# Will this change to a Trainium2 kernel pass its check?

The kernel runs 3 model parts in a row (bertl, mixerl, mpt1b) on the 8 cores of one Trainium2 chip. It is written with Tile and Bass and kept as a source tree under src/, which a build step joins into one file. The check builds it, runs it in the instruction-level simulator with the race detector on, and compares the outputs with a reference. The source before the change passes.

## The change

~~~diff
--- a/src/bertl/attention.py
+++ b/src/bertl/attention.py
@@ -54,7 +54,6 @@
         s.ends(s.pe.last(), *(a[n] for n in ("wq", "wk", "wv", "xT0", "xT1")))
         k.max_banks = (7, 0, 6, 1, 2, 3, 4, 5, 0, 1)
         run(scores.maxima(k, 1, 1, 4))
-        k.stream.open()
         names = [f"x{j}" for j in range(10)] + [f"p{i}" for i in range(4)]
         names += ["ident", "ones", "vecs0", "cols0", "bias", "q0", "q1", "k0", "k1", "v", "bv", "nm", "part", "neg", "ls", "rec"]
         leave(k, names)
--- a/src/common/norms.py
+++ b/src/common/norms.py
@@ -1,4 +1,4 @@
-from src.common.ctx import ALU
+from src.common.ctx import ACT, ALU
 def half_stats(k, ln, h, src, *after):
     s = k.s
     s.dve.wait(*after)
@@ -18,11 +18,15 @@
     return line.mark(line.eng.tensor_scalar(out=out, in0=src, scalar1=mean, scalar2=r, op0=ALU.subtract, op1=ALU.mult))
 def affine16(k, out, t, src, mean, r, gain, bias, m, p):
     s, v = k.s, k.nc.vector
-    s.dve.wait(m)
-    s.dve.wait(s.dve.mark(v.tensor_scalar(out=t[0], in0=src, scalar1=mean, scalar2=None, op0=ALU.subtract)))
-    s.dve.wait(s.dve.mark(v.tensor_tensor(out=t[1], in0=t[0], in1=gain, op=ALU.mult)), p)
+    s.act.wait(m)
+    for n in range(2):
+        c = slice(512 * n, 512 * n + 512)
+        d = s.act.mark(k.nc.scalar.activation(out=t[0][:, c], in_=src[:, c], func=ACT.Identity, scale=-1.0, bias=mean))
+        s.dve.wait(d)
+        g = s.dve.mark(v.tensor_tensor(out=t[1][:, c], in0=t[0][:, c], in1=gain[:, c], op=ALU.mult))
+    s.dve.wait(g, p)
     s.dve.wait(s.dve.mark(v.tensor_scalar(out=t[0], in0=t[1], scalar1=r, scalar2=None, op0=ALU.mult)))
-    return s.dve.mark(v.tensor_tensor(out=out, in0=t[0], in1=bias, op=ALU.add))
+    return s.dve.mark(v.tensor_tensor(out=out, in0=bias, in1=t[0], op=ALU.subtract))
 def affine(k, line, out, t, src, mean, r, gain, bias, m=None, p=None):
     line.wait(m)
     m = line.mark(line.eng.scalar_tensor_tensor(out=t, in0=src, scalar=mean, in1=gain, op0=ALU.subtract, op1=ALU.mult))
--- a/src/common/output.py
+++ b/src/common/output.py
@@ -2,8 +2,8 @@
 Q = 16
 def buffers(k):
     return [k.nc.dram_tensor(f"every{i}", list(o.shape), BF, addr_space="Shared") for i, o in enumerate(k.outs[:2])]
-def gather_rows(link, dst, src):
-    return link.gather(dst, src, "R (j q) c -> S (j R q) c", q=Q)
+def gather_rows(link, dst, src, group=None):
+    return link.gather(dst, src, "R (j q) c -> S (j R q) c", group=group, q=Q)
 def store(k, out, src, act=False):
     with k.tc.If((k.pid_both if act else k.pid) == 0):
         (k.nc.scalar if act else k.nc.sync).dma_start(out=out, in_=src)
--- a/src/common/stream.py
+++ b/src/common/stream.py
@@ -31,13 +31,11 @@
         rows = src[:, c0 : c0 + m].rearrange("(k p) m -> p k m", p=128)
         step = max(1, 1024 // m)
         return [(tensor, tensor[:, i : i + step, :], rows[:, i : i + step, :]) for i in range(0, kt, step)]
-    def _load(self, pieces, ring, gate=0):
+    def _load(self, pieces, ring, gate=False):
         k, sems, counts, done = self.k, self.rings[ring], [0] * ring, {}
         with self._section(done):
             if gate:
-                if gate > self.gates:
-                    self.open()
-                k.nc.sync.wait_ge(self.gate_sem, gate)
+                self._gate()
             for r, (tensor, out, src) in zip(self._next(ring, len(pieces)), pieces):
                 if counts[r]:
                     k.nc.sync.wait_ge(sems[r], counts[r])
@@ -46,18 +44,18 @@
                 done.setdefault((sems[r], counts[r]), []).append(tensor[:])
     def weight(self, tensor, src, c0=0):
         self._load(self._pieces(tensor, src, c0), HEAD)
-    def open(self):
+    def _gate(self):
         self.gates += 1
         self.k.nc.tensor.nop().then_inc(self.gate_sem, 1)
+        self.k.nc.sync.wait_ge(self.gate_sem, self.gates)
     def turn(self):
         with self._section({}):
-            self.open()
-            self.k.nc.sync.wait_ge(self.gate_sem, self.gates)
+            self._gate()
     def later(self, weights, order=(0,) * 4):
         pieces = [iter(self._pieces(*w)) for w in weights]
         self.waiting += [next(pieces[i]) for i in order]
-    def drip(self, n=1, opened=False):
+    def drip(self, n=1):
         if n and self.waiting:
-            self._load(self.waiting[:n], DRIP, self.gates + (not opened))
+            self._load(self.waiting[:n], DRIP, True)
             del self.waiting[:n]
 
--- a/src/schedule.py
+++ b/src/schedule.py
@@ -52,8 +52,8 @@
     k.stream.drip(drips)
 def send_part(k, link, dst, src, group=None):
     link.scatter(k.a[dst][:], k.a[src][:], "R (S q) n -> S (R q) n", group=group, S=8)
-def rows_out(k, link, i, first, last, src):
-    output.gather_rows(link, k.every[i][128 * first : 128 * last, :], src)
+def rows_out(k, link, i, first, last, src, group=None):
+    output.gather_rows(link, k.every[i][128 * first : 128 * last, :], src, group)
 def store_tiles(k, i, first, last):
     out, src = (t[128 * first : 128 * last, :].rearrange("(a e) c -> e a c", e=16) for t in (k.outs[i], k.every[i]))
     output.store(k, out, src)
@@ -66,7 +66,6 @@
         k.pid = k.nc.sync.partition_id()
         k.pid_both = k.nc.partition_id([EngineType.SP, EngineType.Activation])
         link.scatter(a["recvA"][:], a["mixA"][:], "R p S t -> S p R t")
-        k.stream.drip(4, opened=True)
         residual.start_a(k)
         outproj.project_a(k)
         group_b(k, lambda k: outproj.flip(k, "A"))
@@ -92,7 +91,7 @@
         units(0, range(4))
         units(1, (0,))
         part(0)
-        units(1, (1,), 4)
+        units(1, (1,), 8)
         units(1, (2, 3))
         outproj.project_b(k)
         part(1)
@@ -102,12 +101,11 @@
         consts.columns(k, "vecs1", "cols1", 6)
         consts.selectors(k)
         residual.keep(k, "B")
-        units(2, (3,))
+        units(2, (3,), 4)
         units(3, (0,))
         part(2)
         part(3)
-        units(3, (1,), 4)
-        units(3, (2, 3))
+        units(3, (1, 2, 3))
         secondnorm.add_kept(k, "A")
         part(4)
         part(5)
@@ -126,7 +124,7 @@
 def third_link(k):
     a = k.a
     outs = (*(f"alln{c}" for c in range(4)), *(f"mrp{j}" for j in range(6)), *(f"rp{j}" for j in range(6, 10)), "palln0", "palln1")
-    with Link(k, "channels", 12, [*(a[n][:] for n in outs), k.every[0][768:1280, :], k.every[1][0:512, :]]) as link:
+    with Link(k, "channels", 11, [*(a[n][:] for n in outs), k.every[1][0:512, :]]) as link:
         behind = link.group(4)
         down(k, "wd", "hidB", 1, "part7", drips=4)
         for j in (6, 7):
@@ -187,12 +185,14 @@
         secondnorm.add_up(k, "B", [6, 7, 8, 9])
         k.stream.drip(2)
         secondnorm.second_norm(k, "B")
-        rows_out(k, link, 0, 6, 10, a["y0B"][:])
 def fourth_link(k):
     a = k.a
     assert not k.stream.waiting
     copies = ((i, j, j + 1) for i, j in (*((1, j) for j in range(4)), *((0, j) for j in range(4, 10)), (1, 4), (1, 5)))
-    with Link(k, "mpt", 15, [a[f"prp{i}"][:] for i in range(8)] + [k.every[1][512:768, :]] + [a[f"all_y2{p}{g}"][:] for p in "acb" for g in range(2)]) as link:
+    outs = [f"prp{i}" for i in range(8)] + [f"all_y2{p}{g}" for p in "acb" for g in range(2)]
+    with Link(k, "mpt", 15, [*(a[n][:] for n in outs), k.every[0][768:1280, :], k.every[1][512:768, :]]) as link:
+        rest = link.group(2)
+        rows_out(k, link, 0, 6, 10, a["y0B"][:], rest)
         halves = [a[f"palln{h}"] for h in range(2)]
         started = [mlp.begin(k, a["pwu00"], halves, m) for m in range(2)]
         for m in range(8):
@@ -200,7 +200,7 @@
             store_tiles(k, *next(copies))
             if m == 6:
                 finish.finish_last(k)
-                rows_out(k, link, 1, 4, 6, a["y1"][64:96])
+                rows_out(k, link, 1, 4, 6, a["y1"][64:96], rest)
         for i, (g, n) in enumerate(mpt1b.PIECES):
             if i < 4:
                 store_tiles(k, *next(copies))
~~~

## Review

The diff moves the gather of y0B rows for output 0 out of third_link into fourth_link, whose Link gets a group of 2. This look at src/schedule.py from the third_link hunk onward asks how each Link is used, which groups exist there and when every[0] is stored.

~~~text
$ cat -n src/schedule.py | sed -n '122,201p'
122	            up(k, "wu", "allxB", "hidB", m, "bertl", drips=4 * (m == 0))
123	        down(k, "wd", "hidB", 0, "part6")
124	        tokenmix.mix(k)
125	        link.scatter(a["ot"][:], a["o2"][:], "R (S q) j c -> S (j q) (R c)", hold=True, S=8, q=16)
126	def third_link(k):
127	    a = k.a
128	    outs = (*(f"alln{c}" for c in range(4)), *(f"mrp{j}" for j in range(6)), *(f"rp{j}" for j in range(6, 10)), "palln0", "palln1")
129	    with Link(k, "channels", 12, [*(a[n][:] for n in outs), k.every[0][768:1280, :], k.every[1][0:512, :]]) as link:
130	        behind = link.group(4)
131	        down(k, "wd", "hidB", 1, "part7", drips=4)
132	        for j in (6, 7):
133	            send_part(k, link, f"rp{j}", f"part{j}", behind)
134	        gain.fold(k, "cwu", "cols1", mixerl.COL["g_c0"], mixerl.COL["b_c0"], mixerl.COL["b_c0up"], 0)
135	        channelnorm.norm(k)
136	        down(k, "wd", "hidB", 2, "part8")
137	        warm(k, 4, 0)
138	        channelnorm.flip(k)
139	        for c in range(4):
140	            link.gather(a[f"alln{c}"][:], a[f"n1T{c}"][:], "R p k t -> S p R k t")
141	        channelnorm.keep(k)
142	        down(k, "wd", "hidB", 3, "part9")
143	        warm(k, 4, 0)
144	        for j in (8, 9):
145	            send_part(k, link, f"rp{j}", f"part{j}", behind)
146	        early = link.group(3)
147	        folds = iter(range(16))
148	        def unit(name, n_folds, drips=0):
149	            if isinstance(name, tuple):
150	                up(k, "cwu", f"alln{name[0]}", f"mhid{name[0]}", name[1], "mixerl", drips)
151	            else:
152	                c, at = layout.chunk(name)
153	                down(k, "cwd", f"mhid{c}", at, f"mpart{name}", drips)
154	                if name < 4:
155	                    send_part(k, link, f"mrp{name}", f"mpart{name}", early if name < 3 else None)
156	            for _ in range(n_folds):
157	                fold.fold(k, next(folds))
158	        for m in range(4):
159	            unit((0, m), 1)
160	        unit((1, 0), 1)
161	        unit(0, 1)
162	        for m in range(1, 4):
163	            unit((1, m), 1, drips=2 * (m % 2))
164	        for m in range(4):
165	            unit((2, m), 1, drips=2 * (m == 1))
166	        for j in range(1, 4):
167	            unit(j, 1)
168	        finish.add_kept(k)
169	        unit((3, 0), 0)
170	        finish.add_first(k)
171	        finish.finish_first(k, lambda *sums: norm.norm(k, *sums))
172	        k.stream.turn()
173	        for j in (0, 2):
174	            store_tiles(k, 0, j, j + 2)
175	        for m in range(1, 4):
176	            unit((3, m), 0)
177	        norm.flip(k)
178	        for h in range(2):
179	            link.gather(a[f"palln{h}"][:], a[f"pnT{h}"][:], "R p k t -> S p R k t")
180	        rows_out(k, link, 1, 0, 4, a["y1"][0:64])
181	        mpt1b_finish.odd_rows(k)
182	        last = link.group(2)
183	        for j in (4, 5):
184	            unit(j, 0)
185	            send_part(k, link, f"mrp{j}", f"mpart{j}", last)
186	        secondnorm.add_kept(k, "B")
187	        secondnorm.add_up(k, "B", [6, 7, 8, 9])
188	        k.stream.drip(2)
189	        secondnorm.second_norm(k, "B")
190	        rows_out(k, link, 0, 6, 10, a["y0B"][:])
191	def fourth_link(k):
192	    a = k.a
193	    assert not k.stream.waiting
194	    copies = ((i, j, j + 1) for i, j in (*((1, j) for j in range(4)), *((0, j) for j in range(4, 10)), (1, 4), (1, 5)))
195	    with Link(k, "mpt", 15, [a[f"prp{i}"][:] for i in range(8)] + [k.every[1][512:768, :]] + [a[f"all_y2{p}{g}"][:] for p in "acb" for g in range(2)]) as link:
196	        halves = [a[f"palln{h}"] for h in range(2)]
197	        started = [mlp.begin(k, a["pwu00"], halves, m) for m in range(2)]
198	        for m in range(8):
199	            mlp.up(k, a[f"pwu{m // 4}0"], halves, a["phid"], m, None, 0, wm=m % 4, begun=started[m] if m < 2 else None, q=mpt1b.Q)
200	            store_tiles(k, *next(copies))
201	            if m == 6:
~~~

The lines showed that third_link makes groups of 4, 3 and 2 and ends with the gather of y0B, and that fourth_link stores tiles of every through copies. The Link class was not shown. This look asks where Link, group, gather and scatter are defined and used.

~~~text
$ grep -rnE 'class Link|Link\(|def (group|gather|scatter|__enter__|__exit__)|\.group\(|\.gather\(|gather_rows|link\.done|import.*Link' src
src/bertl/attention.py:46:def group_a(k):
src/bertl/attention.py:70:def group_b(k, flip):
src/schedule.py:10:from src.common.exchange import Link
src/schedule.py:56:    output.gather_rows(link, k.every[i][128 * first : 128 * last, :], src)
src/schedule.py:62:    with Link(k, "attention", 6, [a[n][:] for n in ("recvA", "recvB", *(f"allxA{c}" for c in range(4)))]) as link:
src/schedule.py:74:            link.gather(a[f"allxA{c}"][:], a[f"x1TA{c}"][:], "R p k t -> S p R k t")
src/schedule.py:83:    with Link(k, "tokens", 8, [*outs, k.every[0][0:768, :]]) as link:
src/schedule.py:87:        early = link.group(4)
src/schedule.py:101:        link.gather(a["allxB"][:], a["x1TB"][:], "R p k t -> S p R k t")
src/schedule.py:129:    with Link(k, "channels", 12, [*(a[n][:] for n in outs), k.every[0][768:1280, :], k.every[1][0:512, :]]) as link:
src/schedule.py:130:        behind = link.group(4)
src/schedule.py:140:            link.gather(a[f"alln{c}"][:], a[f"n1T{c}"][:], "R p k t -> S p R k t")
src/schedule.py:146:        early = link.group(3)
src/schedule.py:179:            link.gather(a[f"palln{h}"][:], a[f"pnT{h}"][:], "R p k t -> S p R k t")
src/schedule.py:182:        last = link.group(2)
src/schedule.py:195:    with Link(k, "mpt", 15, [a[f"prp{i}"][:] for i in range(8)] + [k.every[1][512:768, :]] + [a[f"all_y2{p}{g}"][:] for p in "acb" for g in range(2)]) as link:
src/schedule.py:220:        link.gather(gathered, src, "R (b x) c -> S (R x) (b c)", x=16)
src/common/section.py:28:    def __enter__(self):
src/common/section.py:47:    def __exit__(self, *exc):
src/common/output.py:5:def gather_rows(link, dst, src):
src/common/output.py:6:    return link.gather(dst, src, "R (j q) c -> S (j R q) c", q=Q)
src/common/exchange.py:2:class Link:
src/common/exchange.py:6:    def __enter__(self):
src/common/exchange.py:10:    def __exit__(self, *exc):
src/common/exchange.py:13:    def group(self, n):
src/common/exchange.py:17:        group = group or self.group(1)
src/common/exchange.py:24:    def scatter(self, out, in_, pattern, hold=False, group=None, **sizes):
src/common/exchange.py:26:    def gather(self, out, in_, pattern, hold=False, group=None, **sizes):
~~~

The diff drops stream.drip(4, opened=True) from first_link, passes four more drips through units in second_link, and moves gating into _gate. This look asks where drip, later, turn, open, gates, gate_sem and affine16 are used over the whole of src/, so that stream positions and callers can be followed.

~~~text
$ grep -rnE 'drip|\.later\(|\.turn\(|\.open\(|gate|affine16|def weight|_section' src
src/mpt1b/loads.py:6:    k.stream.later([_up(k, 0, 0)])
src/mpt1b/loads.py:7:    k.stream.later([_up(k, 1, i) for i in range(2)], (0, 1) * 4)
src/mpt1b/loads.py:9:    k.stream.later([(k.a[f"pwd{i}"], k.ins["mpt1b_w_down"], 512 * i) for i in range(4)], (1, 1, 1, 1, 2, 2, 2, 2, 0, 3, 0, 3, 0, 0, 3, 3))
src/bertl/attention.py:57:        k.stream.open()
src/bertl/scores.py:28:    s.dve.wait(s.dve.mark(nc.vector.tensor_reduce(out=neg, in_=a["part"][:, tiles], axis=AX.X, op=ALU.max, negate=True)))
src/schedule.py:46:def up(k, w, x, hid, m, layer, drips=0):
src/schedule.py:49:    k.stream.drip(drips)
src/schedule.py:50:def down(k, w, hid, j, part, drips=0):
src/schedule.py:52:    k.stream.drip(drips)
src/schedule.py:69:        k.stream.drip(4, opened=True)
src/schedule.py:84:        def units(c, ms, drips=0):
src/schedule.py:86:                up(k, "wu", f"allxA{c}", f"hidA{c}", m, "bertl", drips)
src/schedule.py:122:            up(k, "wu", "allxB", "hidB", m, "bertl", drips=4 * (m == 0))
src/schedule.py:131:        down(k, "wd", "hidB", 1, "part7", drips=4)
src/schedule.py:148:        def unit(name, n_folds, drips=0):
src/schedule.py:150:                up(k, "cwu", f"alln{name[0]}", f"mhid{name[0]}", name[1], "mixerl", drips)
src/schedule.py:153:                down(k, "cwd", f"mhid{c}", at, f"mpart{name}", drips)
src/schedule.py:163:            unit((1, m), 1, drips=2 * (m % 2))
src/schedule.py:165:            unit((2, m), 1, drips=2 * (m == 1))
src/schedule.py:172:        k.stream.turn()
src/schedule.py:188:        k.stream.drip(2)
src/common/stream.py:8:        self.gate_sem, self.gates = k.tc.alloc_semaphore("gate"), 0
src/common/stream.py:13:    def _section(self, done):
src/common/stream.py:18:        with self._section({(sem, 16 * len(parts)): [tensor[:]]}):
src/common/stream.py:22:        with self._section({(self.soft, 16): [t[:] for t in tensors]}):
src/common/stream.py:26:        with self._section({(sem, 16 * len(pairs)): [t[:] for t, _ in pairs]}):
src/common/stream.py:34:    def _load(self, pieces, ring, gate=0):
src/common/stream.py:36:        with self._section(done):
src/common/stream.py:37:            if gate:
src/common/stream.py:38:                if gate > self.gates:
src/common/stream.py:39:                    self.open()
src/common/stream.py:40:                k.nc.sync.wait_ge(self.gate_sem, gate)
src/common/stream.py:47:    def weight(self, tensor, src, c0=0):
src/common/stream.py:50:        self.gates += 1
src/common/stream.py:51:        self.k.nc.tensor.nop().then_inc(self.gate_sem, 1)
src/common/stream.py:53:        with self._section({}):
src/common/stream.py:54:            self.open()
src/common/stream.py:55:            self.k.nc.sync.wait_ge(self.gate_sem, self.gates)
src/common/stream.py:59:    def drip(self, n=1, opened=False):
src/common/stream.py:61:            self._load(self.waiting[:n], DRIP, self.gates + (not opened))
(43 lines in all)
~~~

The first grep showed class Link in src/common/exchange.py with group at line 13 and gather at line 26; the second showed the gate code in src/common/stream.py but was cut before affine16. This look at src/common/exchange.py asks how count, groups and outs become semaphore waits.

~~~text
$ cat -n src/common/exchange.py | sed -n '1,60p'
1	from src.common import layout
2	class Link:
3	    def __init__(self, k, name, sends, outs):
4	        self.k, self.name, self.n = k, name, 0
5	        self.guard = k.tc.collective(replica_groups=layout.GROUPS, shared_outs=outs, sems=sends)
6	    def __enter__(self):
7	        self.cc = self.guard.__enter__()
8	        self.k.link = self
9	        return self
10	    def __exit__(self, *exc):
11	        assert exc[0] or self.n == len(self.cc.sems), (self.name, self.n)
12	        return self.guard.__exit__(*exc)
13	    def group(self, n):
14	        self.n += 1
15	        return Group(self.cc.sems[self.n - 1], n)
16	    def _send(self, out, in_, hold, group, **word):
17	        group = group or self.group(1)
18	        inc = self.cc.remote_dma_broadcast_einops(out, in_, remote_sem=group.sem, **word)
19	        if group.add(inc, [out]) and hold is not None:
20	            self.cc.wait_inc(group.sem, group.total, acquire=group.outs, block_collective=hold)
21	        return group
22	    def landed(self, group):
23	        self.cc.wait_inc(group.sem, group.total, acquire=group.outs, block_collective=True)
24	    def scatter(self, out, in_, pattern, hold=False, group=None, **sizes):
25	        return self._send(out, in_, hold, group, rearrange=pattern, sizes=sizes or None)
26	    def gather(self, out, in_, pattern, hold=False, group=None, **sizes):
27	        return self._send(out, in_, hold, group, repeat=pattern, sizes=sizes or None)
28	class Group:
29	    def __init__(self, sem, n):
30	        self.sem, self.left, self.total, self.outs = sem, n, 0, []
31	    def add(self, inc, outs):
32	        self.left -= 1
33	        self.total += inc
34	        self.outs += outs
35	        return self.left == 0
~~~

The grep pointed to src/common/stream.py as the only file with gate_sem, with lines 34-40 and 49-61 changed by the diff. This look asks which queue and section hold the waits.

~~~text
$ cat -n src/common/stream.py | sed -n '1,64p'
1	HEAD, DRIP = 12, 4
2	class Stream:
3	    def __init__(self, k):
4	        self.k, self.n, self.waiting = k, 0, []
5	        self.rings = {n: [k.tc.alloc_semaphore(f"load{n}_{i}") for i in range(n)] for n in (HEAD, DRIP)}
6	        self.turns = dict.fromkeys(self.rings, 0)
7	        self.soft = k.tc.alloc_semaphore("load_soft")
8	        self.gate_sem, self.gates = k.tc.alloc_semaphore("gate"), 0
9	    def _next(self, ring, n=1):
10	        at = self.turns[ring]
11	        self.turns[ring] += n
12	        return [(at + i) % ring for i in range(n)]
13	    def _section(self, done):
14	        self.n += 1
15	        return self.k.tc.tile_critical(name=f"load{self.n}", done=done)
16	    def load(self, tensor, parts, queue=None):
17	        sem = self.soft if queue is self.k.nc.gpsimd else self.rings[HEAD][self._next(HEAD)[0]]
18	        with self._section({(sem, 16 * len(parts)): [tensor[:]]}):
19	            for out, src in parts:
20	                (queue or self.k.nc.sync).dma_start(out=out, in_=src).then_inc(sem, 16)
21	    def indirect(self, tensors, start):
22	        with self._section({(self.soft, 16): [t[:] for t in tensors]}):
23	            start().then_inc(self.soft, 16)
24	    def rows(self, pairs):
25	        sem = self.rings[HEAD][self._next(HEAD)[0]]
26	        with self._section({(sem, 16 * len(pairs)): [t[:] for t, _ in pairs]}):
27	            for tensor, src in pairs:
28	                self.k.nc.sync.dma_start(out=tensor[0:1, :], in_=src[:].unsqueeze(0)).then_inc(sem, 16)
29	    def _pieces(self, tensor, src, c0=0):
30	        kt, m = tensor.shape[1], tensor.shape[2]
31	        rows = src[:, c0 : c0 + m].rearrange("(k p) m -> p k m", p=128)
32	        step = max(1, 1024 // m)
33	        return [(tensor, tensor[:, i : i + step, :], rows[:, i : i + step, :]) for i in range(0, kt, step)]
34	    def _load(self, pieces, ring, gate=0):
35	        k, sems, counts, done = self.k, self.rings[ring], [0] * ring, {}
36	        with self._section(done):
37	            if gate:
38	                if gate > self.gates:
39	                    self.open()
40	                k.nc.sync.wait_ge(self.gate_sem, gate)
41	            for r, (tensor, out, src) in zip(self._next(ring, len(pieces)), pieces):
42	                if counts[r]:
43	                    k.nc.sync.wait_ge(sems[r], counts[r])
44	                k.nc.sync.dma_start(out=out, in_=src).then_inc(sems[r], 16)
45	                counts[r] += 16
46	                done.setdefault((sems[r], counts[r]), []).append(tensor[:])
47	    def weight(self, tensor, src, c0=0):
48	        self._load(self._pieces(tensor, src, c0), HEAD)
49	    def open(self):
50	        self.gates += 1
51	        self.k.nc.tensor.nop().then_inc(self.gate_sem, 1)
52	    def turn(self):
53	        with self._section({}):
54	            self.open()
55	            self.k.nc.sync.wait_ge(self.gate_sem, self.gates)
56	    def later(self, weights, order=(0,) * 4):
57	        pieces = [iter(self._pieces(*w)) for w in weights]
58	        self.waiting += [next(pieces[i]) for i in order]
59	    def drip(self, n=1, opened=False):
60	        if n and self.waiting:
61	            self._load(self.waiting[:n], DRIP, self.gates + (not opened))
62	            del self.waiting[:n]
~~~

The earlier list was cut before affine16. The diff gives affine16 an ACT pass that reads src, mean and writes t[0] by halves. This look asks who calls affine16.

~~~text
$ grep -rnE 'affine16|half_stats|second_norm|y0B|y1TB|secondnorm|def rstd|negmean' src
src/mpt1b/norm.py:7:    marks = [norms.half_stats(k, ln, 0, banks[0], made[0])]
src/mpt1b/norm.py:8:    marks.append(norms.half_stats(k, ln, 1, banks[1], copy(1, made[1])))
src/bertl/secondnorm.py:26:def second_norm(k, g):
src/bertl/secondnorm.py:31:    with Section(k, "second_norm" + g) as s:
src/bertl/secondnorm.py:32:        marks = [norms.half_stats(k, ln, n, x[:, n, :]) for n in range(2)]
src/bertl/plan.py:13:    "y0B": (86016, (64, 1024), BF, 4, 5),
src/bertl/outproj.py:31:        marks.append(norms.half_stats(k, a[f"ln{i}"], n, x[n], m))
src/schedule.py:4:from src.bertl import outproj, residual, secondnorm
src/schedule.py:111:        secondnorm.add_kept(k, "A")
src/schedule.py:115:            secondnorm.add_up(k, "A", tiles)
src/schedule.py:116:        secondnorm.second_norm(k, "A")
src/schedule.py:186:        secondnorm.add_kept(k, "B")
src/schedule.py:187:        secondnorm.add_up(k, "B", [6, 7, 8, 9])
src/schedule.py:189:        secondnorm.second_norm(k, "B")
src/schedule.py:190:        rows_out(k, link, 0, 6, 10, a["y0B"][:])
src/common/norms.py:2:def half_stats(k, ln, h, src, *after):
src/common/norms.py:19:def affine16(k, out, t, src, mean, r, gain, bias, m, p):
src/mixerl/channelnorm.py:18:        marks = [norms.half_stats(k, ln, 0, pair[:96, 0, :], full[2])]
src/mixerl/channelnorm.py:19:        marks.append(norms.half_stats(k, ln, 1, pair[:96, 1, :], keep(1, full[3])))
src/mixerl/tokennorm.py:9:        marks = [norms.half_stats(k, ln, n, x[:, n * 512 : (n + 1) * 512]) for n in range(2)]
src/mixerl/tokennorm.py:11:        m = norms.affine16(k, a["h"][:], (t[:, :1024], t[:, 1024:]), x[:], mean, r, a["r_gt"][:], a["r_bt"][:], m, p)
~~~

exchange.py lines 16-21 showed that _send acquires a group's outs when the group's last member is added, not at an earlier member. The copies list in schedule.py line 194 has (0, 6) seventh, so its store at m == 6 stands before rest is filled: a read that may have lost its acquire. This look asks what mpt1b pieces follow in the remainder of fourth_link.

~~~text
$ cat -n src/schedule.py | sed -n '195,240p'
195	    with Link(k, "mpt", 15, [a[f"prp{i}"][:] for i in range(8)] + [k.every[1][512:768, :]] + [a[f"all_y2{p}{g}"][:] for p in "acb" for g in range(2)]) as link:
196	        halves = [a[f"palln{h}"] for h in range(2)]
197	        started = [mlp.begin(k, a["pwu00"], halves, m) for m in range(2)]
198	        for m in range(8):
199	            mlp.up(k, a[f"pwu{m // 4}0"], halves, a["phid"], m, None, 0, wm=m % 4, begun=started[m] if m < 2 else None, q=mpt1b.Q)
200	            store_tiles(k, *next(copies))
201	            if m == 6:
202	                finish.finish_last(k)
203	                rows_out(k, link, 1, 4, 6, a["y1"][64:96])
204	        for i, (g, n) in enumerate(mpt1b.PIECES):
205	            if i < 4:
206	                store_tiles(k, *next(copies))
207	            mlp.down(k, a[f"pwd{n}"], a["phid"], g, a[f"ppart{i}"])
208	            link.scatter(a[f"prp{i}"][:], a[f"ppart{i}"][:], "R (S x) n -> S (R x) n", S=8)
209	            if i >= mpt1b.LAG:
210	                finish_piece(k, link, i - mpt1b.LAG)
211	        for i in range(len(mpt1b.PIECES) - mpt1b.LAG, len(mpt1b.PIECES)):
212	            finish_piece(k, link, i)
213	def finish_piece(k, link, i):
214	    g, n = mpt1b.PIECES[i]
215	    part, cols = {0: (None, None), 1: ("a", slice(0, 1024)), 2: ("c", slice(1024, 1536)), 3: ("b", slice(1536, 2048))}[n]
216	    if part:
217	        mpt1b_finish.finish(k, g, part)
218	        first, gathered = 16 * mpt1b.PARTS[part][0], k.a[f"all_y2{part}{g}"][:]
219	        src = k.a[f"y2{part}{g}"][first : first + (cols.stop - cols.start) // 8]
220	        link.gather(gathered, src, "R (b x) c -> S (R x) (b c)", x=16)
221	        output.store(k, k.outs[2][128 * g : 128 * g + 128, cols], gathered, act=i in (5, 6))
~~~

The Link wraps k.tc.collective with shared_outs and wait_inc with acquire (exchange.py lines 5 and 20). What a read of a shared_outs region before its acquire does was not shown. This look asks where lib/concourse defines collective, shared_outs, wait_inc and acquire.

~~~text
$ grep -rnE 'shared_outs|def wait_inc|block_collective|acquire=' lib/concourse
(library or docs, not printed)
~~~

The grep showed src/mixerl/tokennorm.py line 11 as the one affine16 call, with t, x, mean, r, m and p. This look asks where t, x and mean of that call come from.

~~~text
$ cat -n src/mixerl/tokennorm.py | sed -n '1,30p'
1	from src.common import norms
2	from src.common.ctx import BF
3	from src.common.section import Section
4	from src.mixerl.config import EPS
5	def norm(k):
6	    a = k.a
7	    x, ln, t = a["y0A"], a["ln4"], a["t"][:96].bitcast(BF)
8	    with Section(k, "token_norm") as s:
9	        marks = [norms.half_stats(k, ln, n, x[:, n * 512 : (n + 1) * 512]) for n in range(2)]
10	        mean, r, m, p = norms.moments(k, ln, 96, EPS, *marks)
11	        m = norms.affine16(k, a["h"][:], (t[:, :1024], t[:, 1024:]), x[:], mean, r, a["r_gt"][:], a["r_bt"][:], m, p)
12	        s.makes(m, a["h"])
13	        s.ends(m, x, ln, a["t"], a["r_gt"], a["r_bt"])
~~~

The grep of lib/concourse did not show Tile's own rule for a read ahead of acquire: the listing was cut after users under lib/concourse/kernels, besides open_sends.py line 656. tokennorm.py line 8 puts affine16 inside one Section, whose ACT entry was not shown. This look asks what docs say on shared_outs and acquire.

~~~text
$ grep -rnE 'shared_outs|acquire|before the wait_inc|landed' docs
(library or docs, not printed)
~~~

The docs listing named shared_outs in programming-models/02-tile.md line 87 alone. It gave no rule for a read before acquire. This look asks where the library that implements collective handles shared_outs, acquire and reads of bytes still in flight.

~~~text
$ grep -rnE 'shared_outs:|acquire: |shared_outs (or|and|\))|for .* in .*(shared_outs|acquire)|(not|never|un|before it is |before .*)acquired|before (its|the|any) .*(acquire|wait_inc)|in_flight|unacquired' lib/concourse
(library or docs, not printed)
~~~

The grep pointed to lib/concourse/tile.py: shared_outs at lines 692, 2271 and 2329, and acquire at line 732 inside what is likely wait_inc; it printed no rule on early reads. This look asks whether acquire orders just the later users, and whether an earlier read is refused.

~~~text
$ cat -n lib/concourse/tile.py | sed -n '728,807p'
(library or docs, not printed)
~~~

The read of lib/concourse/tile.py lines 737-749 answered that acquire makes this core's later reads wait for arrivals; nothing there orders a read traced earlier, and no refusal of such a read was shown. The (0, 6) store precedes the acquire by trace order. What does the check report on the changed kernel?

## Verdict

1. The change moves the gather into every[0][768:1280] from the end of third_link into fourth_link and puts it in rest = link.group(2).
2. Before, it was a group of one: exchange.py lines 17-20 announced the wait with acquire at once, so every store in fourth_link was traced after it.
3. Now Group.add returns true for the second member, rows_out of y1, which stands in the m == 6 branch (schedule.py lines 201-203).
4. copies (line 194) yields (1,0) to (1,3), then (0,4), (0,5), (0,6). One is taken per m at line 200, so (0,6) is stored at m == 6 before that branch. It reads every[0][768:896], the first tile of the gather.
5. By tile.py lines 739-742, reads and writes of the acquired buffers that this core makes afterwards wait for the arrivals, as do its writes to an SBUF write block shared with them. The (0,6) read is traced earlier, so no wait on the arrivals orders it with the peers' writes. (0,7) onward come after. This fires, likely as a data race; a refusal at build remains open.
6. Link counts close: 12 to 11 loses one slot; 15 stays 8 scatters, 6 gathers and rest.
7. The stream gate closes as an equal open and wait (stream.py lines 37-40); drips stay 12 in the hunks. Earlier tenants of the last four drips' bytes were not read: open.
8. affine16 signs agree and DVE waits for each ACT half; Section's ACT entry was not read: open.

Forecast: data race.

## The check

~~~text
tile_stack_bertl_mixerl_mpt1b.py: 41 modules, 1515 lines
E   concourse.bass_interp.WorkerRaceCondition: Worker process crashed during simulation: 1 (exit code 1)
E   Worker 1 raised bass_rust.RaceCondition: Multi-core race on every0: prior op issued by core 1, current op issued by core 0 (detected on core 0)
E   READ(every0) without proper synchronization with prior op WRITE(every0) that updates collective_6_88 to 132, but this READ only waited on collective_6_88 >= 128. The current op is SDMA packets on HWDGE queue of SP (qSPDynamicHW) engines 0,1,2,3,4,5,6,7,8,9,10,11,12,13,14,15 (#101 on engine 0).
E   Prior Instruction I-2892 :  PL RemoteDMABroadcastHostgenTriggerAnt wait:S[monotonic_255]>=R[Pool_monotonic_255_cnt] out=[dt.bfloat16@every0_set+786432:[[1, 1], [1, 524288]]] in=[dt.bfloat16@timed_kernel/y0B_2856_set:[[1024, 64], [1, 1024]]] contiguous_bytes=2048 remote_sem=137 remote_sem_name=collective_6_88 local_sem_update=SyncUpdate(sync_type='semaphore', id=148, ant_name='DMAHOSTGEN2_88', update_mode='sem-add-imm', update_value=16, update_reg=None) src_stride_d=0 src_stride_i=4194304 src_stride_j=262144 dst_stride_s=32768 dst_stride_i=262144 dst_stride_j=2048 dim_i=4 dim_j=16 dst_shared=True cce=0 cce_dtype=0 replica_group_size=8 port_peer_only=False  layer=timed_kernel
E   Current Instruction I-3011 :  SP DMACopy wait:S[DMAHW2_88]>=16 out=[dt.bfloat16@out_0_set+786432:[[1024, 16], [16384, 8], [1, 1024]]] in=[dt.bfloat16@every0_set+786432:[[1024, 16], [16384, 8], [1, 1024]]] queue=qSPDynamicHW mode=Copy oob_is_err=True cce_op=AluOpType.bypass single_packet=False ant_dge_precooked=False  update:S[DMAHW2_88]+=16 layer=timed_kernel
E   Prior WRITE AP: PhysicalAccessPattern(ap=[[131072, 4], [1024, 16], [1, 1024]], offset=802816, dtype=dt.bfloat16, dynamic_ap_info=None, memref='every0', memsetref='every0_set', shape_register=None, bass_ap=None)
E   Current READ AP: PhysicalAccessPattern(ap=[[1024, 16], [16384, 8], [1, 1024]], offset=786432, dtype=dt.bfloat16, dynamic_ap_info=None, memref='every0', memsetref='every0_set', shape_register=None, bass_ap=None)
E   Shadow view of prior WRITE:1706
E   Shadow view of current READ:1789
E   Prior Instruction Traceback:
E     File "test_sim_stack_bertl_mixerl_mpt1b.py", line 1161, in test_tile_stack_bertl_mixerl_mpt1b
E       _rtest()
E     File "test_sim_stack_bertl_mixerl_mpt1b.py", line 867, in test_tile_stack_bertl_mixerl_mpt1b
E       _ret = tile_stack_bertl_mixerl_mpt1b_kernel(tc, ins, outs)
E     File "src/main.py:6, in tile_stack_bertl_mixerl_mpt1b_kernel
E       schedule__run(tc, ins, outs)
E     File "src/schedule.py:45, in schedule__run
E       schedule__fourth_link(k)
E     File "src/schedule.py:195, in schedule__fourth_link
E       schedule__rows_out(k, link, 0, 6, 10, a["y0B"][:], rest)
E     File "src/schedule.py:56, in schedule__rows_out
E       common_output__gather_rows(link, k.every[i][128 * first : 128 * last, :], src, group)
E     File "src/common/output.py:6, in common_output__gather_rows
E       return link.gather(dst, src, "R (j q) c -> S (j R q) c", group=group, q=common_output__Q)
E     File "src/common/exchange.py:27, in gather
E       return self._send(out, in_, hold, group, repeat=pattern, sizes=sizes or None)
E     File "src/common/exchange.py:18, in _send
E       inc = self.cc.remote_dma_broadcast_einops(out, in_, remote_sem=group.sem, **word)
E     File "concourse/tile.py", line 989, in remote_dma_broadcast_einops
E     File "concourse/bass.py", line 830, in remote_dma_broadcast_einops
E   Current Instruction Traceback:
E     File "test_sim_stack_bertl_mixerl_mpt1b.py", line 1161, in test_tile_stack_bertl_mixerl_mpt1b
E       _rtest()
E     File "test_sim_stack_bertl_mixerl_mpt1b.py", line 867, in test_tile_stack_bertl_mixerl_mpt1b
E       _ret = tile_stack_bertl_mixerl_mpt1b_kernel(tc, ins, outs)
E     File "src/main.py:6, in tile_stack_bertl_mixerl_mpt1b_kernel
E       schedule__run(tc, ins, outs)
E     File "src/schedule.py:45, in schedule__run
...
E       common_output__store(k, out, src)
E     File "src/common/output.py:9, in common_output__store
E       (k.nc.scalar if act else k.nc.sync).dma_start(out=out, in_=src)
E   caused by RuntimeError: in instruction I-3011: OpDebugInfo(OpDebugInfoData { op_name: None, tensorizer_id: None, filename: Some("tile_stack_bertl_mixerl_mpt1b.py"), lineno: Some(984), bass_funcname: Some("common_output__store"), kernel_name: Some("test_tile_stack_bertl_mixerl_mpt1b:timed_kernel"), 
1 failed
~~~

## Finding the cause

The check reported a race on every0: the store of tile 6 read it ahead of the acquire. The y0B gather now runs in fourth_link, and the earlier grep showed plan.py line 13 placing y0B with numbers 4 and 5. This look asks which tiles lie over its bytes.

~~~text
$ cat -n src/bertl/plan.py | sed -n '1,60p'
1	from src.common.ctx import BF, F32
2	from src.common.layout import CHUNKS
3	PLAN = {
4	    "part": (4384, (128, 10, 2, 2), F32, 0, 1),
5	    "bv": (4544, (128, 128), BF, 0, 0),
6	    "neg": (4800, (128, 10, 2), F32, 0, 0),
7	    "wo": (34816, (128, 8, 1024), BF, 0, 2),
8	    "hidB": (38912, (128, 4, 4, 128), BF, 3, 3),
9	    "wu": (51200, (128, 8, 512), BF, 0, 3),
10	    "wd": (59392, (128, 4, 1024), BF, 0, 3),
11	    "recvA": (86016, (128, 8, 96), BF, 0, 1),
12	    "recvB": (87552, (128, 8, 64), BF, 0, 2),
13	    "y0B": (86016, (64, 1024), BF, 4, 5),
14	    "allxB": (100864, (128, 8, 8, 64), BF, 0, 3),
15	    "xT0": (129536, (128, 8, 640), BF, 0, 0),
16	    "xT1": (139776, (128, 8, 640), BF, 0, 0),
17	    "s": (133632, (128, 1024), F32, 1, 3),
18	    "t": (137728, (128, 1024), F32, 1, 3),
19	    "s2": (141824, (128, 1024), F32, 1, 4),
20	    "t2": (170496, (128, 1024), F32, 2, 4),
21	    "wq": (150016, (128, 8, 128), BF, 0, 0),
22	    "wk": (152064, (128, 8, 128), BF, 0, 0),
23	    "wv": (154112, (128, 8, 128), BF, 0, 0),
24	    "q0": (156160, (128, 1280), BF, 0, 1),
25	    "q1": (158720, (128, 1280), BF, 0, 1),
26	    "k0": (161280, (128, 1280), BF, 0, 1),
27	    "k1": (163840, (128, 1280), BF, 0, 1),
28	    "v": (168960, (128, 10, 256), BF, 0, 1),
29	    "nm": (174080, (128, 10, 128), BF, 0, 1),
30	    "mixA": (176640, (128, 8, 96), BF, 0, 1),
31	    "mixB": (178176, (128, 8, 64), BF, 0, 1),
32	    "xbB": (187904, (64, 1024), F32, 0, 2),
33	    "xoA": (202240, (96, 1024), BF, 0, 1),
34	    "xoB": (204288, (64, 1024), BF, 0, 1),
35	    "nrmB": (192000, (64, 1024), BF, 1, 2),
36	    "nrmA": (196096, (96, 1024), BF, 1, 2),
37	    "r_bab": (198144, (96, 1024), F32, 0, 2),
38	    "x1TB": (202240, (128, 8, 64), BF, 2, 2),
39	    "y0A": (209408, (96, 1024), BF, 2, 4),
40	}
41	for _i, _n in enumerate(("bo", "ga", "ba", "gm", "bm", "bd")):
42	    PLAN["r_" + _n] = (67584 + 2048 * _i, (96, 1024), BF, 0, 4 if _n in ("gm", "bm") else 2)
43	for _i, (_a, _b) in enumerate(CHUNKS):
44	    PLAN[f"x1TA{_i}"] = (206336 + 256 * _a, (128, 8, 16 * (_b - _a)), BF, 1, 1)
45	    PLAN[f"allxA{_i}"] = (88576 + 2048 * _a, (128, 8, 8, 16 * (_b - _a)), BF, 0, 2)
46	    PLAN[f"hidA{_i}"] = (203264 + 1024 * _a, (128, 4, _b - _a, 128), BF, 2, 2)
47	for _i in range(4):
48	    PLAN[f"p{_i}"] = (109056 + 2048 * _i, (128, 2, 512), BF, 1, 1)
49	PLAN["ls"] = (117248, (128, 512), F32, 1, 1)
50	PLAN["rec"] = (119296, (128, 512), F32, 1, 1)
51	for _j in range(10):
52	    PLAN[f"x{_j}"] = (109056 + 2048 * _j, (128, 1024), BF, 0, 0)
53	for _j in range(6):
54	    PLAN[f"part{_j}"] = (109056 + 2048 * _j, (128, 1024), BF, 2, 3)
55	    PLAN[f"rp{_j}"] = (121344 + 2048 * _j, (128, 1024), BF, 1, 3)
56	for _j in range(4):
57	    PLAN[f"part{6 + _j}"] = (43008 + 2048 * _j, (128, 1024), BF, 3, 4)
58	    PLAN[f"rp{6 + _j}"] = (100864 + 2048 * _j, (128, 1024), BF, 4, 4)
~~~

The race's semaphore is that of group rest, whose second member stands in the m == 6 branch behind finish_last. A store moved behind that branch must not disturb finish_last. This look asks where finish_last is defined, and where every and outs are touched.

~~~text
$ grep -rnE 'finish_last|\bevery\b|k\.outs|store_tiles|def schedule_phase|phase' src
src/mpt1b/finish.py:7:    rows = k.every[1][0:512, :].rearrange("(g s x two) (b c) -> g s two b x c", g=2, s=8, two=2, b=8)
src/schedule.py:27:    k.every = output.buffers(k)
src/schedule.py:56:    output.gather_rows(link, k.every[i][128 * first : 128 * last, :], src, group)
src/schedule.py:57:def store_tiles(k, i, first, last):
src/schedule.py:58:    out, src = (t[128 * first : 128 * last, :].rearrange("(a e) c -> e a c", e=16) for t in (k.outs[i], k.every[i]))
src/schedule.py:82:    with Link(k, "tokens", 8, [*outs, k.every[0][0:768, :]]) as link:
src/schedule.py:127:    with Link(k, "channels", 11, [*(a[n][:] for n in outs), k.every[1][0:512, :]]) as link:
src/schedule.py:172:            store_tiles(k, 0, j, j + 2)
src/schedule.py:193:    with Link(k, "mpt", 15, [*(a[n][:] for n in outs), k.every[0][768:1280, :], k.every[1][512:768, :]]) as link:
src/schedule.py:200:            store_tiles(k, *next(copies))
src/schedule.py:202:                finish.finish_last(k)
src/schedule.py:206:                store_tiles(k, *next(copies))
src/schedule.py:221:        output.store(k, k.outs[2][128 * g : 128 * g + 128, cols], gathered, act=i in (5, 6))
src/common/output.py:4:    return [k.nc.dram_tensor(f"every{i}", list(o.shape), BF, addr_space="Shared") for i, o in enumerate(k.outs[:2])]
src/common/arena.py:25:            assert last < first2 or last2 < first, f"{name} [{lo}, {hi}) and {name2} [{lo2}, {hi2}) share bytes in one phase"
src/mixerl/finish.py:38:def finish_last(k):
~~~

The check's message named schedule.py line 195 for the gather and line 984 of the joined file for the store. The source now holds the change. This look at lines 14-62 of src/schedule.py asks how run, rows_out and store_tiles stand, before the store is placed behind the branch that fills rest.

~~~text
$ cat -n src/schedule.py | sed -n '14,62p'
14	from src.mixerl import channelnorm, finish, tokenmix, tokennorm
15	from src.mixerl import config as mixerl
16	from src.mixerl import loads as mixerl_loads
17	from src.mixerl import plan as mixerl_plan
18	from src.mpt1b import config as mpt1b
19	from src.mpt1b import finish as mpt1b_finish
20	from src.mpt1b import fold, norm
21	from src.mpt1b import loads as mpt1b_loads
22	from src.mpt1b import plan as mpt1b_plan
23	def run(tc, ins, outs):
24	    k = Ctx(tc, ins, outs)
25	    k.a = Arena(tc.nc, plan_of([plan.PLAN, bertl_plan.PLAN, mixerl_plan.PLAN, mpt1b_plan.PLAN]))
26	    k.sems, k.stream = Sems(tc), stream.Stream(k)
27	    k.every = output.buffers(k)
28	    with tc.manual_schedule():
29	        tc.nc.scalar.preload_act_table_set("natural_log_exp_and_others")
30	        bertl_loads.head(k)
31	        rows.table(k)
32	        consts.matrices(k)
33	        bertl_loads.value_bias(k)
34	        consts.other_heads(k)
35	        bertl_loads.own_rows(k)
36	        mixerl_loads.rows(k)
37	        bertl_loads.rest(k)
38	        bertl_loads.vectors(k, "vecs1", mixerl.VECS)
39	        mixerl_loads.weights(k)
40	        mpt1b_loads.early(k)
41	        rows.broadcast(k, *("r_" + n for n, _ in (*bertl_loads.ROWS, *mixerl_loads.ROWS)))
42	        first_link(k)
43	        second_link(k)
44	        third_link(k)
45	        fourth_link(k)
46	def up(k, w, x, hid, m, layer, drips=0):
47	    cols, col = ("cols0", bertl.COL["b_up"]) if layer == "bertl" else ("cols1", mixerl.COL["b_c0up"])
48	    mlp.up(k, k.a[w], k.a[x], k.a[hid], m, k.a[cols], col)
49	    k.stream.drip(drips)
50	def down(k, w, hid, j, part, drips=0):
51	    mlp.down(k, k.a[w], k.a[hid], j, k.a[part])
52	    k.stream.drip(drips)
53	def send_part(k, link, dst, src, group=None):
54	    link.scatter(k.a[dst][:], k.a[src][:], "R (S q) n -> S (R q) n", group=group, S=8)
55	def rows_out(k, link, i, first, last, src, group=None):
56	    output.gather_rows(link, k.every[i][128 * first : 128 * last, :], src, group)
57	def store_tiles(k, i, first, last):
58	    out, src = (t[128 * first : 128 * last, :].rearrange("(a e) c -> e a c", e=16) for t in (k.outs[i], k.every[i]))
59	    output.store(k, out, src)
60	def first_link(k):
61	    a = k.a
62	    with Link(k, "attention", 6, [a[n][:] for n in ("recvA", "recvB", *(f"allxA{c}" for c in range(4)))]) as link:
~~~

The links are run in the head of src/schedule.py, lines 14-62. The changed fourth_link is still to be seen as it stands. This look asks for its lines around the loop over m and the group rest.

~~~text
$ cat -n src/schedule.py | sed -n '180,215p'
180	        last = link.group(2)
181	        for j in (4, 5):
182	            unit(j, 0)
183	            send_part(k, link, f"mrp{j}", f"mpart{j}", last)
184	        secondnorm.add_kept(k, "B")
185	        secondnorm.add_up(k, "B", [6, 7, 8, 9])
186	        k.stream.drip(2)
187	        secondnorm.second_norm(k, "B")
188	def fourth_link(k):
189	    a = k.a
190	    assert not k.stream.waiting
191	    copies = ((i, j, j + 1) for i, j in (*((1, j) for j in range(4)), *((0, j) for j in range(4, 10)), (1, 4), (1, 5)))
192	    outs = [f"prp{i}" for i in range(8)] + [f"all_y2{p}{g}" for p in "acb" for g in range(2)]
193	    with Link(k, "mpt", 15, [*(a[n][:] for n in outs), k.every[0][768:1280, :], k.every[1][512:768, :]]) as link:
194	        rest = link.group(2)
195	        rows_out(k, link, 0, 6, 10, a["y0B"][:], rest)
196	        halves = [a[f"palln{h}"] for h in range(2)]
197	        started = [mlp.begin(k, a["pwu00"], halves, m) for m in range(2)]
198	        for m in range(8):
199	            mlp.up(k, a[f"pwu{m // 4}0"], halves, a["phid"], m, None, 0, wm=m % 4, begun=started[m] if m < 2 else None, q=mpt1b.Q)
200	            store_tiles(k, *next(copies))
201	            if m == 6:
202	                finish.finish_last(k)
203	                rows_out(k, link, 1, 4, 6, a["y1"][64:96], rest)
204	        for i, (g, n) in enumerate(mpt1b.PIECES):
205	            if i < 4:
206	                store_tiles(k, *next(copies))
207	            mlp.down(k, a[f"pwd{n}"], a["phid"], g, a[f"ppart{i}"])
208	            link.scatter(a[f"prp{i}"][:], a[f"ppart{i}"][:], "R (S x) n -> S (R x) n", S=8)
209	            if i >= mpt1b.LAG:
210	                finish_piece(k, link, i - mpt1b.LAG)
211	        for i in range(len(mpt1b.PIECES) - mpt1b.LAG, len(mpt1b.PIECES)):
212	            finish_piece(k, link, i)
213	def finish_piece(k, link, i):
214	    g, n = mpt1b.PIECES[i]
215	    part, cols = {0: (None, None), 1: ("a", slice(0, 1024)), 2: ("c", slice(1024, 1536)), 3: ("b", slice(1536, 2048))}[n]
~~~

plan.py line 13 gave y0B bytes from 86016 with the pair 4, 5, and arena.py line 25 asserts on such pairs. A send in fourth_link may read y0B later than planned. This look at src/common/arena.py asks what the pair does.

~~~text
$ cat -n src/common/arena.py | sed -n '1,50p'
1	from src.common.ctx import BF, F32, I32
2	BASE = 16512
3	SIZE = 212800
4	BYTES = {BF: 2, F32: 4, I32: 4}
5	def plan_of(layers):
6	    plan = {}
7	    for rows in layers:
8	        for name, row in rows.items():
9	            assert name not in plan, name
10	            plan[name] = row
11	    return plan
12	def check(plan):
13	    spans = []
14	    for name, (off, shape, dt, first, last) in plan.items():
15	        size = BYTES[dt]
16	        for n in shape[1:]:
17	            size *= n
18	        assert off % 32 == 0 and off + size <= SIZE, (name, off, size)
19	        spans.append((off, off + size, first, last, name))
20	    spans.sort()
21	    for i, (lo, hi, first, last, name) in enumerate(spans):
22	        for lo2, hi2, first2, last2, name2 in spans[i + 1 :]:
23	            if lo2 >= hi:
24	                break
25	            assert last < first2 or last2 < first, f"{name} [{lo}, {hi}) and {name2} [{lo2}, {hi2}) share bytes in one phase"
26	class Arena:
27	    def __init__(self, nc, plan):
28	        check(plan)
29	        self.nc, self.plan, self.placed = nc, plan, {}
30	        self.pairs = [nc.alloc_psum_tensor(f"pair{i}", [128, 2, 512], F32) for i in range(4)]
31	    def __getitem__(self, name):
32	        if name not in self.placed:
33	            off, shape, dt, _, _ = self.plan[name]
34	            self.placed[name] = self.nc.alloc_sbuf_tensor_at(name, list(shape), dt, offset=BASE + off)
35	        return self.placed[name]
36	    def bank(self, i):
37	        return self.pairs[i // 2][:, i % 2, :]
~~~

schedule.py line 25 names the mpt1b plan as one of the joined plans, whose tiles may share y0B's bytes from 86016 to 88064 after pair number 5. This look asks which offsets and pairs the mpt1b tiles have there.

~~~text
$ cat -n src/mpt1b/plan.py | sed -n '1,60p'
1	from src.common.ctx import BF, F32
2	PLAN = {
3	    "odd": (6144, (128, 2, 128), BF, 4, 5),
4	    "fold0": (137728, (128, 512), F32, 4, 4),
5	    "fold1": (139776, (128, 512), F32, 4, 4),
6	    "phid": (96768, (128, 8, 2, 128), BF, 5, 5),
7	    "pn": (117248, (96, 1024), BF, 5, 5),
8	}
9	for _n, _at, _first in (("00", 145920, 1), ("01", 179200, 1), ("10", 154112, 2), ("11", 162304, 2)):
10	    PLAN["pwu" + _n] = (_at, (128, 8, 512), BF, _first, 5)
11	for _i, (_at, _first) in enumerate(((187904, 4), (198144, 3), (51200, 4), (59392, 4))):
12	    PLAN[f"pwd{_i}"] = (_at, (128, 8, 512), BF, _first, 5)
13	for _i in range(2):
14	    PLAN[f"palln{_i}"] = (127488 + 2048 * _i, (128, 8, 4, 32), BF, 4, 5)
15	    PLAN[f"pnT{_i}"] = (119296 + 256 * _i, (128, 4, 32), BF, 5, 5)
16	for _i in range(8):
17	    PLAN[f"prp{_i}"] = (100864 + 1024 * _i, (128, 512), BF, 5, 5)
18	    PLAN[f"ppart{_i}"] = (109056 + 1024 * _i, (128, 512), BF, 5, 5)
19	for _i in range(2):
20	    PLAN[f"all_y2a{_i}"] = (10240 + 2048 * _i, (128, 1024), BF, 5, 5)
21	    PLAN[f"all_y2c{_i}"] = (14336 + 1024 * _i, (128, 512), BF, 5, 5)
22	    PLAN[f"all_y2b{_i}"] = (16384 + 1024 * _i, (128, 512), BF, 5, 5)
23	    for _j, _n in enumerate("acb"):
24	        PLAN[f"y2{_n}{_i}"] = (67584 + 768 * _i + 256 * _j, (128, 128), BF, 5, 5)
~~~

The grep placed finish_last at src/mixerl/finish.py line 38, traced between the present store and the y1 gather. This look asks which tiles finish_last reads and writes, and whether it touches every or outs that a store set behind the branch would read.

~~~text
$ cat -n src/mixerl/finish.py | sed -n '1,60p'
1	from src.common.consts import window
2	from src.common.ctx import ALU
3	from src.common.section import Section
4	PARTS = ((range(0, 4), slice(0, 64), 2), (range(4, 6), slice(64, 96), 2))
5	COLS = [slice(n * 512, (n + 1) * 512) for n in range(2)]
6	def _add_up(k, part, js, start):
7	    nc, a, s = k.nc, k.a, k.s
8	    tiles, rows, pair = PARTS[part]
9	    for j in js:
10	        marks = []
11	        for n in range(2):
12	            bank, rhs = a.pairs[pair][rows, n, :], a[f"mrp{j}"][:, COLS[n]]
13	            mm = nc.tensor.matmul(bank, lhsT=window(a["sel"], j, rows), rhs=rhs, start=start and j == tiles[0], stop=j == tiles[-1])
14	            marks.append(s.pe.mark(mm) if j == js[-1] else None)
15	    s.ends(marks[1], a["sel"], *(a[f"mrp{j}"] for j in js))
16	    return marks
17	def add_kept(k):
18	    nc, a = k.nc, k.a
19	    with Section(k, "add_kept_m") as s:
20	        for n in range(2):
21	            for i in range(2):
22	                mm = nc.tensor.matmul(a.pairs[PARTS[0][2]][:64, n, :], lhsT=a["ident"][:64, :64], rhs=a["kept"][:, i, COLS[n]], start=i == 0, stop=False)
23	        s.ends(s.pe.mark(mm), a["ident"], a["kept"], a.pairs[PARTS[0][2]])
24	def add_first(k):
25	    with Section(k, "add_first_m") as s:
26	        s.ends(_add_up(k, 0, range(3), False)[1], k.a.pairs[PARTS[0][2]])
27	def finish_first(k, then):
28	    nc, a = k.nc, k.a
29	    pair = a.pairs[PARTS[0][2]]
30	    with Section(k, "finish_m0") as s:
31	        banks, made = [pair[:64, n, :] for n in range(2)], _add_up(k, 0, range(3, 4), False)
32	        def copy(n, *after):
33	            s.act.wait(*after)
34	            return s.act.mark(nc.scalar.copy(out=a["y1"][:64, COLS[n]], in_=banks[n]))
35	        then(banks, made, copy)
36	        s.makes(s.act.last(), a["y1"])
37	        s.ends(s.act.last(), pair)
38	def finish_last(k):
39	    nc, a = k.nc, k.a
40	    _, rows, pair = PARTS[1]
41	    with Section(k, "finish_m1") as s:
42	        made = _add_up(k, 1, PARTS[1][0], True)
43	        for n in range(2):
44	            s.dve.wait(made[n])
45	            m = s.dve.mark(nc.vector.tensor_tensor(out=a["y1"][rows, COLS[n]], in0=a.pairs[pair][rows, n, :], in1=a["x1m"][rows, COLS[n]], op=ALU.add))
46	        s.makes(m, a["y1"])
47	        s.ends(m, a["x1m"], a.pairs[pair])
~~~

The lines answered: arena.py line 25 refuses shared bytes in one phase, and in mpt1b/plan.py no tile begins within y0B's 86016 to 88064; finish_last writes y1 and touches neither every nor outs. Does moving the store behind the branch that fills rest remove the race?

The check names a race on every0: core 0's SP DMACopy I-3011 reads offset 786432, which is row 768 of 1024 columns and so tile 6, waiting on collective_6_88 >= 128 where core 1's y0B broadcast I-2892 raises it to 132. The change made that gather the first member of rest = link.group(2) (schedule.py lines 194-195). Group.add in exchange.py lines 31-35 lets _send announce the acquire only at the second member, the y1 gather at line 203. The seventh entry of copies, (0, 6), is taken by store_tiles at line 200 with m == 6, ahead of line 203, so it is traced before the acquire. Moving the gather and joining it to rest, without moving that store, set it off.

~~~diff
--- a/src/schedule.py
+++ b/src/schedule.py
@@ -197,10 +197,10 @@
         started = [mlp.begin(k, a["pwu00"], halves, m) for m in range(2)]
         for m in range(8):
             mlp.up(k, a[f"pwu{m // 4}0"], halves, a["phid"], m, None, 0, wm=m % 4, begun=started[m] if m < 2 else None, q=mpt1b.Q)
-            store_tiles(k, *next(copies))
             if m == 6:
                 finish.finish_last(k)
                 rows_out(k, link, 1, 4, 6, a["y1"][64:96], rest)
+            store_tiles(k, *next(copies))
         for i, (g, n) in enumerate(mpt1b.PIECES):
             if i < 4:
                 store_tiles(k, *next(copies))
~~~

The race on every0 should disappear: the (0, 6) store is now traced after the acquire of rest, as (0, 7) to (0, 9) and the two late y1 tiles already were. Slot counts and sends stay the same, so the check likely passes; the second-link drips and the ACT pass of affine16 remain the less certain parts.

~~~text
tile_stack_bertl_mixerl_mpt1b.py: 41 modules, 1515 lines
Relative error of output 0 in the simulator: 3.329e-03
Relative error of output 1 in the simulator: 5.073e-03
Relative error of output 2 in the simulator: 5.772e-03
1 passed
~~~

The fix was run again with one part left out at a time (lines of the changed kernel):
- src/schedule.py:200: needed; without it: E   StopIteration
- src/schedule.py:204: needed; without it: E   AssertionError: relative error 7.744639e-01 > 2e-2 in output 0

## Why

In fourth_link (src/schedule.py), the change makes the y0B gather into every[0][768:1280] the first member of rest = link.group(2). Link._send in src/common/exchange.py announces the acquire when the group's last member is added, here the y1 gather in the m == 6 branch. The seventh entry of copies, (0, 6), was stored just before that branch. The race detector reported core 0's SP DMACopy reading every0 at offset 786432 after waiting on collective_6_88 >= 128, while core 1's y0B broadcast raises it to 132. Moving the store_tiles line below the branch, the one edit between the two runs, gave a pass.

Across these versions, the stores of every[0] tiles 6 to 9 held when all were traced after their gather's acquire, and failed when the tile 6 store was traced before it.

Read before the verdict: src/schedule.py:122-201, src/common/exchange.py:1-60, src/common/stream.py:1-64, src/schedule.py:195-240, src/mixerl/tokennorm.py:1-30, lib/concourse/tile.py:728-807.
